# Will this change to a Trainium2 kernel pass its check?

The kernel runs 3 model parts in a row (lintf, moonenc, read2) on the 8 cores of one Trainium2 chip. It is written with Tile and Bass and kept as a source tree under src/, which a build step joins into one file. The check builds it, runs it in the instruction-level simulator with the race detector on, and compares the outputs with a reference. The source before the change passes.

## The change

~~~diff
--- a/src/common/exchange.py
+++ b/src/common/exchange.py
@@ -1,10 +1,16 @@
 from src.common.names import ALL
+def _send(tc, dst, src, **how):
+    nc = tc.nc
+    n = nc.next_id()
+    recv = tc.alloc_semaphore(f"recv{n}", fresh=True)
+    loc = tc.alloc_semaphore(f"loc{n}")
+    with tc.tile_critical(name=f"send{n}"):
+        nc.gpsimd.remote_dma_broadcast_einops(dst, src, remote_sem=recv, local_sem=loc, **how)
+        nc.gpsimd.wait_ge(recv, 16)
+        nc.gpsimd.wait_ge(loc, nc.gpsimd.remote_dma_broadcast_local_sem_inc)
+        nc.gpsimd.clobber_nop([nc.gpsimd.lower_ap(dst)])
 def gather(tc, dst, src, pattern, **sizes):
-    with tc.collective(replica_groups=ALL, shared_outs=[dst], sems=1) as cc:
-        inc = cc.remote_dma_broadcast_einops(dst, src, remote_sem=cc.sems[0], repeat=pattern, sizes=sizes or None)
-        cc.wait_inc(cc.sems[0], inc, acquire=[dst])
+    _send(tc, dst, src, repeat=pattern, sizes=sizes or None)
 def scatter(tc, dst, src, pattern, **sizes):
-    with tc.collective(replica_groups=ALL, shared_outs=[dst], sems=1) as cc:
-        inc = cc.remote_dma_broadcast_einops(dst, src, remote_sem=cc.sems[0], rearrange=pattern, sizes=sizes or None)
-        cc.wait_inc(cc.sems[0], inc, acquire=[dst])
+    _send(tc, dst, src, rearrange=pattern, sizes=sizes or None)
 
~~~

## Review

The change replaces the collective in gather and scatter of src/common/exchange.py by a critical block with a fresh remote semaphore and a clobber of dst. Which files call gather or scatter, and with which dst and src tiles?

~~~text
$ grep -rnE 'gather\(|scatter\(|exchange|_send\(|remote_dma|collective\(' src
src/common/exchange.py:2:def gather(tc, dst, src, pattern, **sizes):
src/common/exchange.py:3:    with tc.collective(replica_groups=ALL, shared_outs=[dst], sems=1) as cc:
src/common/exchange.py:4:        inc = cc.remote_dma_broadcast_einops(dst, src, remote_sem=cc.sems[0], repeat=pattern, sizes=sizes or None)
src/common/exchange.py:6:def scatter(tc, dst, src, pattern, **sizes):
src/common/exchange.py:7:    with tc.collective(replica_groups=ALL, shared_outs=[dst], sems=1) as cc:
src/common/exchange.py:8:        inc = cc.remote_dma_broadcast_einops(dst, src, remote_sem=cc.sems[0], rearrange=pattern, sizes=sizes or None)
src/moonenc/draft.py:3:from src.common import exchange
src/moonenc/draft.py:83:            exchange.gather(tc, kA[:].rearrange("p r u f -> p r (u f)"), qkT[:, 1].rearrange("p u f -> p (u f)"), "R p f -> S p R f")
src/moonenc/draft.py:85:            exchange.gather(tc, vA[:], va[:], "R (i r) c -> S (R r) i c", r=16)
src/moonenc/draft.py:138:        exchange.gather(tc, dram[:, :, :], mine[:, :], "R p f -> S R p f")
src/read2/draft.py:2:from src.common import exchange
src/read2/draft.py:83:        exchange.gather(tc, parts[:], part[:], "R p f -> S p R f")
src/read2/draft.py:128:        exchange.gather(tc, packs[:], pack[:], "R p f -> S p R f")
src/read2/draft.py:130:        exchange.gather(tc, mss[:], st[:, 0:2], "R p f -> S p R f")
src/lintf/draft.py:3:from src.common import exchange
src/lintf/draft.py:108:        exchange.scatter(tc, mixA[:], mixT[:].rearrange("p s i r -> p s (i r)"), "R p S f -> S p R f")
src/lintf/draft.py:126:        exchange.gather(tc, h2A[:].rearrange("p r j f -> p r (j f)"), h2[:].rearrange("p j f -> p (j f)"), "R p f -> S p R f")
src/lintf/draft.py:144:        exchange.scatter(tc, got[:], part[:], "R (S r) i c -> S (i r) R c", r=16)
src/lintf/draft.py:159:    exchange.gather(tc, dram[:, :, :], mine[:, :], "R p f -> S R p f")
~~~

The grep lists the users: gather or scatter is called in src/moonenc/draft.py, src/read2/draft.py and src/lintf/draft.py, ten calls beside the definitions. From its lines 108, 126, 144 and 159: where are mixA, h2A, got and their sources placed in src/lintf/draft.py, and who reads them around the sends?

~~~text
$ cat -n src/lintf/draft.py | sed -n '92,162p'
92	                    a = ps.tile([P, P], F32, name="a", bufs=2)
93	                    nc.tensor.matmul(a[:], kT[rows, j * P : (j + 1) * P], qT[rows, i * P : (i + 1) * P], start=True, stop=True)
94	                    ab = sb.tile([P, P], BF, name="ab")
95	                    if i == j:
96	                        nc.vector.tensor_tensor(ab[:], a[:], causal[:], OP.mult)
97	                    else:
98	                        nc.scalar.copy(ab[:], a[:])
99	                    nc.tensor.matmul(o[:], ab[:], va[:, j, h, :], start=j == 0, stop=j == i)
100	                rec = sb.tile([P, 1], F32, name="rec")
101	                nc.vector.tensor_scalar_add(rec[:], o[:, 64:65], 1e-6)
102	                nc.vector.reciprocal(rec[:], rec[:])
103	                nc.vector.tensor_scalar_mul(mix[:, h, :], o[:, 0:64], rec[:])
104	            tp = ps.tile([P, 8, P], BF, name="tp", bufs=2)
105	            nc.tensor.transpose(tp[:, 0, :], mix[:].rearrange("p h e -> p (h e)"), ident[:])
106	            nc.vector.tensor_copy(mixT[:, :, i, :], tp[:, 0, :].rearrange("p (s r) -> p s r", r=16))
107	        mixA = wp.tile([P, 8, 96], BF, name="mixA")
108	        exchange.scatter(tc, mixA[:], mixT[:].rearrange("p s i r -> p s (i r)"), "R p S f -> S p R f")
109	        x2 = wp.tile([96, 1024], F32, name="x2")
110	        for n in range(2):
111	            s = slice(n * 512, n * 512 + 512)
112	            acc = ps.tile([P, 512], F32, name="big", bufs=1)
113	            for r in range(8):
114	                nc.tensor.matmul(acc[:96, :], mixA[:, r, :], wo[:, r, s], start=r == 0, stop=False)
115	            nc.tensor.matmul(acc[:96, :], ones[:, :96], bo[:, s], start=False, stop=True)
116	            nc.vector.tensor_add(x2[:, s], acc[:96, :], xo[:, s])
117	        mv, rstd = stats(nc, sb, x2, 96, 1024, 512)
118	        xh2 = wp.tile([96, 1024], BF, name="xh2")
119	        nc.vector.tensor_scalar(xh2[:], x2[:], mv[:96, 0:1], rstd[:96, :], OP.subtract, OP.mult)
120	        h2 = wp.tile([P, 8, 96], BF, name="h2")
121	        tp = ps.tile([P, 8, P], BF, name="tp", bufs=2)
122	        for j in range(8):
123	            nc.tensor.transpose(tp[:, j, :96], xh2[:, j * P : (j + 1) * P], ident[:96, :96])
124	            nc.vector.tensor_scalar(h2[:, j, :], tp[:, j, :96], cols["g_m"][:, j : j + 1], cols["b_m"][:, j : j + 1], OP.mult, OP.add)
125	        h2A = wp.tile([P, 8, 8, 96], BF, name="h2A")
126	        exchange.gather(tc, h2A[:].rearrange("p r j f -> p r (j f)"), h2[:].rearrange("p j f -> p (j f)"), "R p f -> S p R f")
127	        hid = wp.tile([P, 4, 6, 128], BF, name="hid")
128	        hv = h2A[:].rearrange("p r j (i q) -> p j i r q", q=16)
129	        for m in range(4):
130	            for t in range(2):
131	                acc = ps.tile([P, 384], F32, name="acc", bufs=2)
132	                for j in range(8):
133	                    for i in range(3):
134	                        nc.tensor.matmul(acc[:, i * 128 : (i + 1) * 128].rearrange("p (r q) -> p r q", q=16), wu[:, j, m * P : (m + 1) * P], hv[:, j, 3 * t + i, :, :], start=j == 0 and i == 0, stop=j == 7 and i == 2, skip_group_check=True)
135	                nc.scalar.activation(hid[:, m, 3 * t : 3 * t + 3, :].rearrange("p i q -> p (i q)"), acc[:], AF.Gelu_apprx_tanh, bias=cols["b_mup"][:, m : m + 1])
136	        part = wp.tile([P, 6, 1024], BF, name="part")
137	        for i in range(6):
138	            for n in range(2):
139	                acc = ps.tile([P, 512], F32, name="big", bufs=1)
140	                for m in range(4):
141	                    nc.tensor.matmul(acc[:], hid[:, m, i, :], wd[:, m, n * 512 : (n + 1) * 512], start=m == 0, stop=m == 3)
142	                nc.vector.tensor_copy(part[:, i, n * 512 : (n + 1) * 512], acc[:])
143	        got = wp.tile([96, 8, 1024], BF, name="got")
144	        exchange.scatter(tc, got[:], part[:], "R (S r) i c -> S (i r) R c", r=16)
145	        y0 = tc_y0(tc, nc, ps, wp, got, ones, bd, x2, ident)
146	    return y0
147	def tc_y0(tc, nc, ps, wp, got, ones, bd, x2, ident):
148	    y = wp.tile([96, 1024], BF, name="y")
149	    for n in range(2):
150	        s = slice(n * 512, n * 512 + 512)
151	        acc = ps.tile([P, 512], F32, name="big", bufs=1)
152	        for r in range(8):
153	            nc.tensor.matmul(acc[:96, :], ident[:96, :96], got[:, r, s], start=r == 0, stop=False)
154	        nc.tensor.matmul(acc[:96, :], ones[:, :96], bd[:, s], start=False, stop=True)
155	        nc.vector.tensor_add(y[:, s], acc[:96, :], x2[:, s])
156	    dram = nc.dram_tensor("y0_all", [8, 96, 1024], BF)
157	    mine = nc.dram_tensor("y0_mine", [96, 1024], BF)
158	    nc.sync.dma_start(mine[:, :], y[:])
159	    exchange.gather(tc, dram[:, :, :], mine[:, :], "R p f -> S R p f")
160	    return dram, mine
~~~

Those lines show wp tiles as dst at 107, 125 and 143 of src/lintf/draft.py and DRAM y0_all at 156; their frees are not shown. From the diff: where does the library define the collective, its shared_outs, the fresh semaphore, tile_critical, lower_ap, clobber_nop and the broadcast?

~~~text
$ grep -rnE 'def (collective|tile_critical|alloc_semaphore|remote_dma_broadcast_einops|remote_dma_broadcast|clobber_nop|lower_ap|wait_inc|next_id)\b|shared_outs|fresh|remote_dma_broadcast_local_sem_inc' lib/concourse
(library or docs, not printed)
~~~

The grep pointed to tile_rust.pyi, alloc_semaphore at line 734 and tile_critical at 849, to bass.py line 811 and to custom_comms/integration.py line 427; the collective did not appear in the lines shown. From the tile_critical hit: what is its signature, and does the stub say which waits surround a critical block?

~~~text
$ cat -n lib/concourse/tile_rust.pyi | sed -n '832,911p'
(library or docs, not printed)
~~~

Those stub lines give the signature of tile_critical, with a sync engine and a done map, but did not show what fresh ids guarantee or which waits surround the block. From the diff's names: which docs pages state the cross-core rules for collectives, critical blocks, remote broadcasts and fresh semaphores?

~~~text
$ grep -rnE 'tc\.collective|shared_outs|tile_critical|remote_dma_broadcast|fresh=True|clobber_nop|remote_sem' docs
(library or docs, not printed)
~~~

The grep pointed to 02-tile.md lines 86-87, 118-140, 180 and 324, and collectives.md line 380, which has a remote DMA into a peer ordered after a handshake in whose replica group the peer is. Hazards: dst overwritten early, the count of 16, the deletion of the handshake, engine order. Does bass.py say anything of remote_sem counts or readiness?

~~~text
$ cat -n lib/concourse/bass.py | sed -n '811,890p'
(library or docs, not printed)
~~~

In those lines the broadcast is forwarded, with a separate bir_kernel_barrier argument; they did not show the counts or readiness. Where are the stub that bass.py delegates to and the collective?

~~~text
$ grep -rnE 'def remote_dma_broadcast_einops\b|remote_sem.* (by|reaches|gets|receives|increment|once|each)|remote_dma_broadcast_local_sem_inc|def collective\(' lib/concourse
(library or docs, not printed)
~~~

The grep pointed to bass_core_rust.pyi line 284 for the stub of the broadcast and to tile.py line 2266 for the collective; it did not show the counts themselves. From line 284: does the stub say how much one broadcast adds to the receivers' remote semaphore?

~~~text
$ cat -n lib/concourse/bass_core_rust.pyi | sed -n '284,363p'
(library or docs, not printed)
~~~

The stub gives only signatures, so the added count per broadcast stays open here. The first grep showed two gathers at lines 83 and 85 of src/moonenc/draft.py. Are kA and vA reused across loop turns there, and who reads them?

~~~text
$ cat -n src/moonenc/draft.py | sed -n '44,123p'
44	            def norm(gain, name):
45	                mv, rstd = stats(nc, sb, x, T, D, D)
46	                xh = sb.tile([T, D], BF, name="mxh")
47	                nc.vector.tensor_scalar(xh[:], x[:], mv[:T, 0:1], rstd[:T, :], OP.subtract, OP.mult)
48	                hT = wp.tile([105, 4, T], BF, name=name)
49	                tp = ps.tile([P, 4, P], BF, name="mtp", bufs=1)
50	                for b in range(4):
51	                    nc.tensor.transpose(tp[:104, b, :T], xh[:, 104 * b : 104 * b + 104], ident[:T, :T])
52	                    nc.vector.tensor_scalar_mul(hT[:104, b, :], tp[:104, b, :T], gain[:, b : b + 1])
53	                return hT
54	            hT = norm(g["g_a"], f"mhT{l}")
55	            qk = wp.tile([T, 2, H, 64], BF, name=f"mqk{l}")
56	            nc.vector.memset(qk[:], 0.0)
57	            va = wp.tile([T, H * E], BF, name=f"mva{l}")
58	            for n in "vqk":
59	                acc = ps.tile([P, 512], F32, name="macc", bufs=2)
60	                for b in range(4):
61	                    nc.tensor.matmul(acc[:T, :D], hT[:104, b, :], w[n][:, b, :], start=b == 0, stop=b == 3)
62	                if n == "v":
63	                    nc.vector.tensor_copy(va[:], acc[:T, :D])
64	                    continue
65	                o = qk[:, "qk".index(n)]
66	                a = acc[:T, :D].rearrange("p (h e) -> p h e", e=E)
67	                nc.vector.tensor_copy(o[:, :, 32:E], a[:, :, 32:E])
68	                ev, od = (a[:, :, 0:32].rearrange("p h (m two) -> p two h m", two=2)[:, k] for k in (0, 1))
69	                oe, oo = (o[:, :, 0:32].rearrange("p h (m two) -> p two h m", two=2)[:, k] for k in (0, 1))
70	                c, s = (cs[k][:].unsqueeze(1).to_broadcast([T, H, 16]) for k in ("cos", "sin"))
71	                t = [sb.tile([T, H, 16], F32, name=f"mr{k}") for k in range(4)]
72	                for k, (u, f) in enumerate(((ev, c), (od, s), (od, c), (ev, s))):
73	                    nc.vector.tensor_tensor(t[k][:], u, f, OP.mult)
74	                nc.vector.tensor_tensor(oe, t[0][:], t[1][:], OP.subtract)
75	                nc.vector.tensor_tensor(oo, t[2][:], t[3][:], OP.add)
76	            qkT = wp.tile([P, 2, 4, T], BF, name=f"mqkT{l}")
77	            for k in range(2):
78	                tp = ps.tile([P, 4, P], BF, name="mtp", bufs=1)
79	                for u in range(4):
80	                    nc.tensor.transpose(tp[:, u, :T], qk[:, k, 2 * u : 2 * u + 2, :].rearrange("p h e -> p (h e)"), ident[:T, :T])
81	                nc.vector.tensor_copy(qkT[:, k], tp[:, :, :T])
82	            kA = wp.tile([P, 8, 4, T], BF, name=f"mkA{l}")
83	            exchange.gather(tc, kA[:].rearrange("p r u f -> p r (u f)"), qkT[:, 1].rearrange("p u f -> p (u f)"), "R p f -> S p R f")
84	            vA = wp.tile([P, 6, D], BF, name=f"mvA{l}")
85	            exchange.gather(tc, vA[:], va[:], "R (i r) c -> S (R r) i c", r=16)
86	            mix = wp.tile([T, H, E], BF, name=f"mmix{l}")
87	            om = ps.tile([P, H, 64], F32, name="mom", bufs=1)
88	            rs = wp.tile([T, H], F32, name=f"mrs{l}")
89	            for h in range(H):
90	                u, rows = h // 2, slice(64 * (h % 2), 64 * (h % 2) + E)
91	                sc = ps.tile([P, 2, 512], F32, name="msc", bufs=1)
92	                for n in range(2):
93	                    kv = kA[rows, :, u, :].rearrange("p r (i q) -> p i r q", q=16)[:, 3 * n : 3 * n + 3]
94	                    nc.tensor.matmul(sc[:T, n, :384].rearrange("p (i r q) -> p i r q", i=3, q=16), qkT[rows, 0, u, :], kv, start=True, stop=True)
95	                mx = sb.tile([T, 1], F32, name="mmx")
96	                nc.vector.tensor_reduce(mx[:], sc[:T, :, :384], AX.XY, OP.max)
97	                nc.vector.tensor_scalar_mul(mx[:], mx[:], -SCALE)
98	                pr = sb.tile([T, 6, P], BF, name="mpr")
99	                nc.scalar.activation(pr[:].rearrange("p (n r) f -> p n (r f)", n=2), sc[:T, :, :384], AF.Exp, bias=mx[:], scale=SCALE, accum_out=rs[:, h : h + 1])
100	                tp = ps.tile([P, 6, T], BF, name="mpt", bufs=1)
101	                for i in range(6):
102	                    nc.tensor.transpose(tp[:, i, :], pr[:, i, :], ident[:T, :T])
103	                pT = sb.tile([P, 6, T], BF, name="mpT")
104	                nc.vector.tensor_copy(pT[:], tp[:])
105	                for i in range(6):
106	                    nc.tensor.matmul(om[:T, h, :E], pT[:, i, :], vA[:, i, E * h : E * h + E], start=i == 0, stop=i == 5)
107	            nc.vector.reciprocal(rs[:], rs[:])
108	            nc.vector.tensor_tensor(mix[:], om[:T, :, :E], rs[:].unsqueeze(2).to_broadcast([T, H, E]), OP.mult)
109	            mT = wp.tile([104, 4, T], BF, name=f"mmT{l}")
110	            tp = ps.tile([P, 4, P], BF, name="mtp", bufs=1)
111	            for b in range(4):
112	                nc.tensor.transpose(tp[:104, b, :T], mix[:].rearrange("p h e -> p (h e)")[:, 104 * b : 104 * b + 104], ident[:T, :T])
113	            nc.vector.tensor_copy(mT[:], tp[:104, :, :T])
114	            acc = ps.tile([P, 512], F32, name="macc", bufs=2)
115	            for b in range(4):
116	                nc.tensor.matmul(acc[:T, :D], mT[:, b, :], w["o"][:, b, :], start=b == 0, stop=b == 3)
117	            nc.vector.tensor_add(x[:], x[:], acc[:T, :D])
118	            hT = norm(g["g_m"], f"mhM{l}")
119	            nc.sync.dma_start(hT[104:105, 3, :], ones[:, :T])
120	            hid = wp.tile([P, 13, T], BF, name=f"mhid{l}")
121	            for m0 in range(0, 13, 5):
122	                n = min(5, 13 - m0)
123	                acc = ps.tile([P, 512], F32, name="macc", bufs=2)
~~~

Lines 82 and 84 of src/moonenc/draft.py name kA and vA with the turn l, so one turn's names differ from the next; lines 94 and 106 read them on the tensor engine. Where are wp and the pools of the other stages opened, and in what order do the stages run?

~~~text
$ grep -rnE 'tile_pool\(|for l in|^def |barrier|name="parts"|name="packs"|name="mss"|TileContext|(lintf|moonenc|read2)[a-z_.]*\(|draft\.[a-z_]+\(' src
src/main.py:8:def input_shard_spec():
src/main.py:16:def tile_stack_lintf_moonenc_read2_kernel(tc, ins, outs):
src/main.py:19:    with tc.tile_pool(name="consts", bufs=1) as cp:
src/main.py:24:        dram, mine = lintf.run(tc, ins, pid, ident, mask)
src/main.py:26:        y1 = moonenc.run(tc, ins, pid, ident, mine)
src/main.py:28:        y2 = read2.run(tc, ins, ident, y1)
src/common/consts.py:3:def identity(nc, out):
src/common/consts.py:5:def causal(nc, out):
src/common/exchange.py:2:def gather(tc, dst, src, pattern, **sizes):
src/common/exchange.py:6:def scatter(tc, dst, src, pattern, **sizes):
src/moonenc/draft.py:8:def run(tc, ins, pid, ident, y0):
src/moonenc/draft.py:11:    with tc.tile_pool(name="mw", bufs=1) as wp, tc.tile_pool(name="ms", bufs=2) as sb, tc.tile_pool(name="mp", bufs=1, space=MemoryType.PSUM) as ps:
src/moonenc/draft.py:26:        for l in range(2):
src/read2/draft.py:7:def run(tc, ins, ident, y1):
src/read2/draft.py:10:    with tc.tile_pool(name="rw", bufs=1) as wp, tc.tile_pool(name="rs", bufs=2) as sb, tc.tile_pool(name="rp", bufs=1, space=MemoryType.PSUM) as ps:
src/build.py:19:def path_of(module):
src/build.py:23:def bound(nodes):
src/build.py:158:def load(name):
src/build.py:168:def main():
src/lintf/draft.py:6:def stats(nc, sb, x, rows, width, chunk):
src/lintf/draft.py:19:def run(tc, ins, pid, ident, causal):
src/lintf/draft.py:22:    with tc.tile_pool(name="lw", bufs=1) as wp, tc.tile_pool(name="ls", bufs=2) as sb, tc.tile_pool(name="lp", bufs=1, space=MemoryType.PSUM) as ps:
src/lintf/draft.py:147:def tc_y0(tc, nc, ps, wp, got, ones, bd, x2, ident):
~~~

Pools lw, mw and rw at lines 22, 11 and 10 of the drafts use bufs=1; main.py lines 24, 26 and 28 call lintf, moonenc and read2 in turn. The docs grep pointed to 02-tile.md lines 86-87: what protects a remote write?

~~~text
$ cat -n docs/trainium-docs/programming-models/02-tile.md | sed -n '76,138p'
(library or docs, not printed)
~~~

By default and without done=, the engines that a section's body uses are held on entering it until, at the least, the kinds of work that line 120 lists are done, as far as Tile scheduled them earlier in the same context. For a pool placed over memory that earlier pools have given back, line 87 wants, for other cores' writes into a tile, the tile listed with the signal that permits them (release=, or synchronizes= of remote_sem_update) or in the collective's shared_outs. Whether names in a pool share bytes was not shown. No tile in src/ is named parts, packs or mss: which pool and name back these destinations in read2, lines 83, 128, 130?

~~~text
$ cat -n src/read2/draft.py | sed -n '62,138p'
62	        for b, (o, n) in enumerate(BLK):
63	            nc.tensor.matmul(acc[:, : 2 * HID], hT[:n, b, :], gu[:n, b, :], start=b == 0, stop=b == 4)
64	        th = sb.tile([P, HID], F32, name="rth")
65	        nc.scalar.activation(th[:], acc[:, :HID], AF.Tanh, scale=0.5)
66	        nc.vector.scalar_tensor_tensor(th[:], th[:], 1.0, acc[:, :HID], OP.add, OP.mult)
67	        hid = sb.tile([P, HID], BF, name="rhid")
68	        nc.vector.scalar_tensor_tensor(hid[:], th[:], 0.5, acc[:, HID : 2 * HID], OP.mult, OP.mult)
69	        hidT = wp.tile([P, 2, P], BF, name="rhidT")
70	        tp = ps.tile([P, 5, P], BF, name="rtp", bufs=1)
71	        nc.tensor.transpose(tp[:, 0, :], hid[:, :128], ident[:])
72	        nc.tensor.transpose(tp[:64, 1, :], hid[:, 128:], ident[:])
73	        nc.vector.tensor_copy(hidT[:, 0, :], tp[:, 0, :])
74	        nc.vector.tensor_copy(hidT[:64, 1, :], tp[:64, 1, :])
75	        part = wp.tile([P, D], BF, name="rpart")
76	        o2 = ps.tile([P, 2, 512], F32, name="ro", bufs=1)
77	        for n in range(2):
78	            c = slice(288 * n, 288 * n + 288)
79	            nc.tensor.matmul(o2[:, n, :288], hidT[:, 0, :], wd[:, 0, c], start=True, stop=False)
80	            nc.tensor.matmul(o2[:, n, :288], hidT[:64, 1, :], wd[:64, 1, c], start=False, stop=True)
81	        nc.vector.tensor_copy(part[:].rearrange("p (n c) -> p n c", n=2), o2[:, :, :288])
82	        parts = wp.tile([P, 8, D], BF, name="rparts")
83	        exchange.gather(tc, parts[:], part[:], "R p f -> S p R f")
84	        o2 = ps.tile([P, 2, 512], F32, name="ro", bufs=1)
85	        for n in range(2):
86	            for r in range(8):
87	                nc.tensor.matmul(o2[:, n, :288], ident[:], parts[:, r, 288 * n : 288 * n + 288], start=r == 0, stop=r == 7)
88	        nc.vector.tensor_add(x[:].rearrange("p (n c) -> p n c", n=2), x[:].rearrange("p (n c) -> p n c", n=2), o2[:, :, :288])
89	        hT = norm(x[:], g_o, "rhO")
90	        st = wp.tile([P, 8], F32, name="rst")
91	        run_m, run_s, new_m, alpha, gs, nm = (st[:, i : i + 1] for i in range(6))
92	        o = wp.tile([P, D], F32, name="rout")
93	        for g in range(6):
94	            lg = ps.tile([P, 2, 512], F32, name="rlg", bufs=1)
95	            for n in range(2):
96	                for b, (_, k) in enumerate(BLK):
97	                    nc.tensor.matmul(lg[:, n, :], hT[:k, b, :], tabT[:k, b, g * 1024 + n * 512 : g * 1024 + n * 512 + 512], start=b == 0, stop=b == 4)
98	            nc.vector.tensor_reduce(new_m, lg[:], AX.XY, OP.max)
99	            if g:
100	                nc.vector.tensor_tensor(new_m, new_m, run_m, OP.max)
101	                nc.vector.tensor_tensor(alpha, run_m, new_m, OP.subtract)
102	                nc.scalar.activation(alpha, alpha, AF.Exp)
103	            nc.vector.tensor_copy(run_m, new_m)
104	            nc.vector.tensor_scalar_mul(nm, new_m, -1.0)
105	            pr = sb.tile([P, 8, P], BF, name="rpr")
106	            nc.scalar.activation(pr[:].rearrange("p (n a) f -> p n (a f)", n=2), lg[:], AF.Exp, bias=nm, accum_out=gs)
107	            if g:
108	                nc.vector.scalar_tensor_tensor(run_s, run_s, alpha, gs, OP.mult, OP.add)
109	            else:
110	                nc.vector.tensor_copy(run_s, gs)
111	            tp = ps.tile([P, 8, P], BF, name="rpt", bufs=1)
112	            for v in range(8):
113	                nc.tensor.transpose(tp[:, v, :], pr[:, v, :], ident[:])
114	            pT = sb.tile([P, 8, P], BF, name="rpT")
115	            nc.vector.tensor_copy(pT[:], tp[:])
116	            o2 = ps.tile([P, 2, 512], F32, name="ro", bufs=1)
117	            for n in range(2):
118	                for v in range(8):
119	                    nc.tensor.matmul(o2[:, n, :288], pT[:, v, :], tab[:, g * 8 + v, 288 * n : 288 * n + 288], start=v == 0, stop=v == 7)
120	            ov = o[:].rearrange("p (n c) -> p n c", n=2)
121	            if g:
122	                nc.vector.scalar_tensor_tensor(ov, ov, alpha, o2[:, :, :288], OP.mult, OP.add)
123	            else:
124	                nc.vector.tensor_copy(ov, o2[:, :, :288])
125	        pack = wp.tile([P, D], BF, name="rpack")
126	        nc.vector.tensor_copy(pack[:], o[:])
127	        packs = wp.tile([P, 8, D], BF, name="rpacks")
128	        exchange.gather(tc, packs[:], pack[:], "R p f -> S p R f")
129	        mss = wp.tile([P, 8, 2], F32, name="rmss")
130	        exchange.gather(tc, mss[:], st[:, 0:2], "R p f -> S p R f")
131	        ms = mss[:]
132	        M = wp.tile([P, 1], F32, name="rM")
133	        nc.vector.tensor_reduce(M[:], ms[:, :, 0], AX.X, OP.max)
134	        cf = wp.tile([P, 8], F32, name="rcf")
135	        nc.vector.tensor_scalar(cf[:], ms[:, :, 0], M[:], None, OP.subtract)
136	        nc.scalar.activation(cf[:], cf[:], AF.Exp)
137	        den = wp.tile([P, 8], F32, name="rden")
138	        nc.vector.tensor_tensor(den[:], cf[:], ms[:, :, 1], OP.mult)
~~~

Read2 lines 82, 127 and 129 give rparts, rpacks and rmss to the rw pool, and the lines read show no second allocation under those names; whether different names may share bytes was not shown. Still open are the count of 16, the fresh guarantee, and the missing entry handshake at the first scatter. Does the check accept the kernel with these three points unverified?

## Verdict

1. The diff replaces tc.collective, with shared_outs=[dst] and one semaphore, by a critical section holding the broadcast, waits on recv and loc, and a clobber of dst.
2. Before, each exchange had the collective's entry barrier, which collectives.md line 380 counts among the handshakes to put before a remote DMA if the peer is in the replica group, and shared_outs, one of the places where 02-tile.md line 87 lets the tile be listed. Neither remains.
3. Overwrite of a peer's dst: by 02-tile.md line 120, by default and without done=, the engines that a body uses hold at the section's entry for, among others, users of pool tiles and DMAs that count on a semaphore of Tile, where Tile scheduled them earlier in the same context. If 16 requires all senders, one exchange completes after every peer has reached it. Likely only peer work between two exchanges could then collide with the next dst. mixA, h2A, got (lintf 107, 125, 143), mkA and mvA with l (moonenc 82, 84), and rparts, rpacks, rmss (read2 82, 127, 129) have separate names in bufs=1 pools, likely separate bytes.
4. Pools mw and rw may lie on older bytes; the sections at lintf 159 and moonenc 138 likely finish their users first. Lines after moonenc 138 were not read.
5. Source reuse and readers: loc is waited for; by line 121, by default and without done=, a later access in conflict with the body, here a read of the clobbered dst, waits until the engines of the body are done.
6. Semaphores: each send allocates its own pair. That one exchange adds 16, and that fresh tolerates early increments, remains open.
7. The heaviest risk is the first scatter without handshake, open; mixA shows no earlier user in lines 92-107. Likely it passes.

Forecast: passes.

## The check

~~~text
tile_stack_lintf_moonenc_read2.py: 7 modules, 519 lines
Relative error of output 0 in the simulator: 3.109e-03
Relative error of output 1 in the simulator: 3.564e-03
Relative error of output 2 in the simulator: 1.008e-02
1 passed
~~~

## What the pass rests on

The check passed, so the three open points did no harm; the output does not show why. The buffer choice likely weighs most: without the collective's handshake, nothing read so far orders a peer's use of dst after the previous exchange before the next send. This edit gives both turns of line 26 in src/moonenc/draft.py one kA name. Does the check still pass when the slot is shared?

Line 82 of src/moonenc/draft.py names kA by turn, so each turn has its own slot in pool mw, bufs=1. With one name, turn 1 lands on turn 0's slot. A core's section entry waits for that core's own readers at line 94 but for no peer's, and after the vA exchange of turn 0 no exchange stands before the kA send of turn 1. A faster peer's rows can then overwrite kA while a slower core's tensor engine still reads it; the race detector should report this.

~~~diff
--- a/src/moonenc/draft.py
+++ b/src/moonenc/draft.py
@@ -79,7 +79,7 @@
                 for u in range(4):
                     nc.tensor.transpose(tp[:, u, :T], qk[:, k, 2 * u : 2 * u + 2, :].rearrange("p h e -> p (h e)"), ident[:T, :T])
                 nc.vector.tensor_copy(qkT[:, k], tp[:, :, :T])
-            kA = wp.tile([P, 8, 4, T], BF, name=f"mkA{l}")
+            kA = wp.tile([P, 8, 4, T], BF, name="mkA")
             exchange.gather(tc, kA[:].rearrange("p r u f -> p r (u f)"), qkT[:, 1].rearrange("p u f -> p (u f)"), "R p f -> S p R f")
             vA = wp.tile([P, 6, D], BF, name=f"mvA{l}")
             exchange.gather(tc, vA[:], va[:], "R (i r) c -> S (R r) i c", r=16)
~~~

The build should succeed, and the simulator should stop with RaceCondition between a peer's remote write of kA in turn 1 and a tensor-engine read of kA from turn 0, line 94.

~~~text
tile_stack_lintf_moonenc_read2.py: 7 modules, 519 lines
E   concourse.bass_interp.WorkerRaceCondition: Worker process crashed during simulation: 1 (exit code 1), 2 (exit code 1), 3 (exit code 1), 4 (exit code 1), 5 (exit code 1), 6 (exit code 1), 7 (exit code 1), 8 (exit code 1)
E   Worker 1 raised bass_rust.RaceCondition: Multi-core race on mkA_1715: prior op issued by core 0, current op issued by core 3 (detected on core 0)
E   WRITE(mkA_1715) without proper synchronization with prior op READ(mkA_1302) which is core 0 PE instruction #1056, but this WRITE is only synchronized with core 0 PE instructions through #1054.
E   Prior Instruction I-1323 :  PE Matmult out=[dt.float32@msc_1321_set+512:[[1024, 96], [1, 384]]] in=[dt.bfloat16@mkA_1302_set+48:[[3072, 52], [16, 3], [384, 8], [1, 16]], dt.bfloat16@mqkT0_1289_set:[[768, 52], [1, 96]]] start_tensor_calc=True stop_tensor_calc=True tile_size=(64, 128) tile_position=(0, 0) ldweights=False  update:S[PE_88]++1 layer=timed_kernel
E   Current Instruction I-1719 :  PL RemoteDMABroadcastHostgenTriggerAnt out=[dt.bfloat16@mkA_1715_set:[[3072, 128], [1, 3072]]] in=[dt.bfloat16@mqkT1_1702_set+384:[[768, 128], [1, 384]]] contiguous_bytes=768 remote_sem=113 remote_sem_name=recv1716 local_sem_update=SyncUpdate(sync_type='semaphore', id=114, ant_name='loc1716', update_mode='sem-add-imm', update_value=16, update_reg=None) src_stride_d=0 src_stride_i=262144 src_stride_j=0 dst_stride_s=768 dst_stride_i=262144 dst_stride_j=0 dim_i=128 dim_j=1 dst_shared=False cce=0 cce_dtype=0 replica_group_size=8 port_peer_only=False  layer=timed_kernel
E   Prior READ AP: PhysicalAccessPattern(ap=[[3072, 52], [16, 3], [384, 8], [1, 16]], offset=48, dtype=dt.bfloat16, dynamic_ap_info=None, memref='mkA_1302', memsetref='mkA_1302_set', shape_register=None, bass_ap=None)
E   Current WRITE AP: PhysicalAccessPattern(ap=[[3072, 128], [1, 384]], offset=1152, dtype=dt.bfloat16, dynamic_ap_info=None, memref='mkA_1715', memsetref='mkA_1715_set', shape_register=None, bass_ap=None)
E   Shadow view of prior READ:700
E   Shadow view of current WRITE:690
E   Prior Instruction Traceback:
E     File "test_sim_stack_lintf_moonenc_read2.py", line 1161, in test_tile_stack_lintf_moonenc_read2
E       _rtest()
E     File "test_sim_stack_lintf_moonenc_read2.py", line 867, in test_tile_stack_lintf_moonenc_read2
E       _ret = tile_stack_lintf_moonenc_read2_kernel(tc, ins, outs)
E     File "src/main.py:26, in tile_stack_lintf_moonenc_read2_kernel
E       y1 = moonenc_draft__run(tc, ins, pid, ident, mine)
E     File "src/moonenc/draft.py:94, in moonenc_draft__run
E       nc.tensor.matmul(sc[:moonenc_draft__T, n, :384].rearrange("p (i r q) -> p i r q", i=3, q=16), qkT[rows, 0, u, :], kv, start=True, stop=True)
E   Current Instruction Traceback:
E     File "test_sim_stack_lintf_moonenc_read2.py", line 1161, in test_tile_stack_lintf_moonenc_read2
E       _rtest()
E     File "test_sim_stack_lintf_moonenc_read2.py", line 867, in test_tile_stack_lintf_moonenc_read2
E       _ret = tile_stack_lintf_moonenc_read2_kernel(tc, ins, outs)
E     File "src/main.py:26, in tile_stack_lintf_moonenc_read2_kernel
E       y1 = moonenc_draft__run(tc, ins, pid, ident, mine)
E     File "src/moonenc/draft.py:83, in moonenc_draft__run
E       common_exchange__gather(tc, kA[:].rearrange("p r u f -> p r (u f)"), qkT[:, 1].rearrange("p u f -> p (u f)"), "R p f -> S p R f")
E     File "src/common/exchange.py:13, in common_exchange__gather
E       common_exchange___send(tc, dst, src, repeat=pattern, sizes=sizes or None)
E     File "src/common/exchange.py:8, in common_exchange___send
E       nc.gpsimd.remote_dma_broadcast_einops(dst, src, remote_sem=recv, local_sem=loc, **how)
E     File "concourse/bass.py", line 830, in remote_dma_broadcast_einops
E   (The other workers' errors are in this exception's `raised`, and on stderr.)
1 failed
~~~

## Why

In the changed kernel, _send in src/common/exchange.py opens its critical section with the broadcast and only then waits on recv and loc, so the body holds no wait for a peer ahead of the send. The change passes with line 82 of src/moonenc/draft.py naming kA by turn: turn 1's rows go to another tile than the one line 94 reads in turn 0. With the one name mkA, the run ended in RaceCondition: core 3's broadcast wrote mkA_1715, synchronized with core 0's PE instructions only through #1054, while the read of mkA_1302 at line 94 was #1056. The runs do not isolate the count of 16, the fresh recv, the other destinations or the first scatter. Here the gathers into kA held with a name per turn, and raced with one shared name under _send.

Read before the verdict: src/lintf/draft.py:92-162, lib/concourse/tile_rust.pyi:832-911, lib/concourse/bass.py:811-890, lib/concourse/bass_core_rust.pyi:284-363, src/moonenc/draft.py:44-123, docs/trainium-docs/programming-models/02-tile.md:76-138, src/read2/draft.py:62-138.
